# Will this change to a Trainium2 kernel pass its check?

The kernel runs 3 model parts in a row (tinystar, lstm, stablelm) on the 8 cores of one Trainium2 chip. It is written with Tile and Bass and kept as a source tree under src/, which a build step joins into one file. The check builds it, runs it in the instruction-level simulator with the race detector on, and compares the outputs with a reference. The source before the change passes.

## The change

~~~diff
--- a/src/duet.py
+++ b/src/duet.py
@@ -83,15 +83,18 @@
     def turned_mix(self, half):
         return lambda s: self.decode.turn(s, half)
     def ahead(self):
-        return {0: {FORGET: (self.warm(3),)}, 2: {FORGET: (self.own_rows(1),), IN: (self.first_rows(1),)}, 5: {FORGET: (self.weigh(1),)},
+        return {0: {FORGET: (self.warm(3),)}, 1: {IN: (self.release,)}, 2: {FORGET: (self.own_rows(1),), IN: (self.first_rows(1),)}, 5: {FORGET: (self.weigh(1),)},
                 7: {FORGET: (self.taken(1),), CELL: (self.total(0), self.total(1)), OUT: (self.turned_mix(0), self.turned_mix(1))}}
+    def release(self, s):
+        s.early(s.act, self.ls.xsend)
+        s.hand(s.act, self.ls.xsend)
     def turned(self, s):
         heads.turned(s, self.arena, self.c, self.sl)
     def pieces(self):
         low, high, y0, y1 = (0, 1), (2, 3), list(self.outputs.y0.values()), self.outputs.y1
         return (
-            (self.second_drive, self.pump(2), self.warm(4), self.turn(9)),
-            (self.own_inputs(0), self.pump(2), self.drive(1, low + high), self.own_rows(0), self.first_rows(0), self.drive(2, low), self.decode.prepare,
+            (self.second_drive, self.pump(2), self.drive(1, low), self.warm(2), self.turn(9)),
+            (self.own_inputs(0), self.pump(2), self.drive(1, high), self.own_rows(0), self.first_rows(0), self.drive(2, low), self.decode.prepare,
              self.turn(3), self.stored(y0[0])),
             (self.pump(3), self.drive(2, high), self.drive(3, low + high), self.warm(4, 7), self.own_inputs(1), self.fold(1), self.own_inputs(2)),
             (self.pump(2), self.turned, self.fold(2), self.qkv(0), self.qkv(1), self.rotate, self.stored(y0[1])),
@@ -109,17 +112,15 @@
         store = lambda *ns: [lambda: out.store_tokens(*ns)]
         mixes = [lambda h=h: self.exchange.gather(sl.mixall[h][:].rearrange("p r u b -> p r (u b)"), sl.mixt[h][:].rearrange("p u b -> p (u b)"))
                  for h in range(2)]
-        ahead = {2: [lambda: self.exchange.gather(sl.x[:], ls.first[:])], 7: mixes}
-        inputs = lambda i: [lambda: start.send_inputs(ls, self.exchange, i)]
-        behind = (inputs(1) + first(0), inputs(2) + first(1) + store(0), [], first(2) + store(1), first(3, 0), first(4) + store(2, 3), first(5) + store(4),
-                  self.rows_sent(1) + store(5) + [lambda i=i: out.store_rows(i, act=True) for i in range(2)])
+        ahead = {1: [lambda: start.send_inputs(ls, self.exchange, 2)], 2: [lambda: self.exchange.gather(sl.x[:], ls.first[:])], 7: mixes}
+        behind = (first(0), first(1) + store(0), [], first(2) + store(1), first(3, 0), first(4) + store(2, 3), first(5) + store(4),
+                  store(5) + [lambda: out.store_rows(0, act=True)])
         return [(ahead.get(n, []), b) for n, b in enumerate(behind)]
-    def rows_sent(self, *pairs):
-        return [lambda: self.exchange.to_first(*(self.outputs.rows(self.ls, i) for i in pairs))]
     def run(self, outputs):
         self.outputs = outputs
         lanes, arena, c, ls, sl, ahead = self.lanes, self.arena, self.c, self.ls, self.sl, self.ahead()
-        start.send_inputs(ls, self.exchange, 0)
+        for i in range(2):
+            start.send_inputs(ls, self.exchange, i)
         with Section(lanes, "start_state") as s:
             start.start_state(s, arena, c, ls)
             for n in (1, 2):
@@ -137,10 +138,11 @@
             output.run(lanes, arena, sl, half)
         with Section(lanes, "rows") as s:
             self.own_rows(7)(s)
-        rows = [outputs.rows(ls, *at) for at in ((2,), (3, 0), (3, 1))]
+        rows = [outputs.rows(ls, *at) for at in ((1,), (2,), (3, 0), (3, 1))]
         last = [(sl.y2all[half][part], sl.y2[half][part], lambda r, half=half, part=part: sl.y2all[half][part, r, :], range(8))
                 for half, part in enumerate((slice(0, 64), slice(64, 128)))]
-        self.exchange.to_first(*rows[:2], *last, rows[2], settle=ls.y0[:])
+        self.exchange.to_first(*rows[:3], *last, rows[3], settle=ls.y0[:])
+        outputs.store_rows(1, act=True)
         for at in ((2,), (3, 0), (3, 1)):
             outputs.store_rows(*at)
         for half in range(2):
--- a/src/lstm/config.py
+++ b/src/lstm/config.py
@@ -3,7 +3,7 @@
 FT = 6
 FIRST_I, PER = 32, 12
 IN, FORGET, CELL, OUT = range(4)
-AHEAD = (2, 4, 2)
+AHEAD = (2, 2, 4)
 def sent(n):
     i = 0
     while n >= AHEAD[i]:
~~~

## Review

The diff changes src/duet.py in ahead, pieces, the list behind and run, and sets AHEAD to (2, 2, 4) in src/lstm/config.py. This look asks how src/duet.py defines drive, pump, release's callers and the order in which the pieces and the sends are issued.

~~~text
$ cat -n src/duet.py | sed -n '1,80p'
1	from src.common import norm
2	from src.common.order import Section
3	from src.common.types import Act
4	from src.common.warm import warm
5	from src.lstm import cell, project, start, steps
6	from src.lstm.config import CELL, FORGET, IN, OUT
7	from src.stablelm import attend, heads, load, output
8	class Early:
9	    def __init__(self, lanes, arena, c, ls, sl, keys, ins, vectors):
10	        self.arena, self.c, self.ls, self.sl, self.keys, self.ins, self.lane = arena, c, ls, sl, keys, ins, vectors
11	    def vectors(self, s):
12	        load.small(s, self.ins, self.sl, self.lane)
13	    def columns(self, s):
14	        load.columns(s, self.arena, self.c, self.sl, 4)
15	    def hidden(self, s):
16	        self.keys.turn(s, 20)
17	    def wait(self, s):
18	        heads.shift(s, self.arena, self.c, self.sl, 0, 4)
19	        heads.fold(s, self.sl, 0)
20	    def hand_over(self, s, ready):
21	        start.turned(s, self.arena, self.c, self.ls, ready)
22	class Duet:
23	    def __init__(self, lanes, arena, c, ls, sl, keys, stream, exchange):
24	        self.lanes, self.arena, self.c, self.ls, self.sl, self.stream, self.exchange = lanes, arena, c, ls, sl, stream, exchange
25	        self.keys, self.decode, self.own = keys, attend.Decode(lanes.nc, arena, c, sl), lanes.dma()
26	    def turn(self, n):
27	        return lambda s: self.keys.turn(s, n)
28	    def pump(self, n, behind=False):
29	        def piece(s):
30	            if behind:
31	                s.sp.wait(s.dve, s.dve.n)
32	            self.stream.pump(s, n, 2)
33	        return piece
34	    def drive(self, i, quarters, step=(0, 1)):
35	        return lambda s: cell.drive(s, self.arena, self.ls, i, quarters, step)
36	    def second_drive(self, s):
37	        self.drive(0, range(4), (1,))(s)
38	    def fold(self, n):
39	        return lambda s: heads.fold(s, self.sl, n)
40	    def warm(self, n, bank=5):
41	        def piece(s):
42	            warm(s, self.arena, bank, self.c.ident[:], self.ls.w_back[:, 0, :], n)
43	            s.done(s.pe, self.c.ident)
44	        return piece
45	    def stored(self, *tensors):
46	        return lambda s: s.hold(s.dve, s.stated + 1, *tensors)
47	    def own_inputs(self, i):
48	        return lambda s: project.own_columns(s, self.c, self.ls, s.dve, i)
49	    def own_rows(self, *steps):
50	        def piece(s):
51	            for i, n in enumerate(steps):
52	                project.rows(s, self.arena, self.c, self.ls, n, 7 - i % 2, s.dve if i % 2 else s.act)
53	        return piece
54	    def first_rows(self, n):
55	        return lambda s: project.first_rows(s, self.arena, self.ls, n, 6)
56	    def own_columns(self, s):
57	        load.own_input(s, self.c, self.sl, self.own)
58	    def qkv(self, part):
59	        return lambda s: heads.project(s, self.arena, self.c, self.sl, part)
60	    def rotate(self, s):
61	        heads.rotate(s, self.sl)
62	    def queries(self, s):
63	        heads.spread(s, self.arena, self.c, self.sl, self.decode)
64	    def new_scores(self, s):
65	        heads.new_scores(s, self.arena, self.sl)
66	    def scores(self, g):
67	        return lambda s: self.decode.scores(s, g)
68	    def rows(self, *groups):
69	        return lambda s: self.decode.rows(s, *groups)
70	    def weigh(self, g):
71	        return lambda s: self.decode.weigh(s, g)
72	    def spread(self, g):
73	        return lambda s: self.decode.spread(s, g)
74	    def mixed(self, g):
75	        return lambda s: self.decode.mix(s, g)
76	    def taken(self, half):
77	        def piece(s):
78	            self.decode.take(s, 2 * half)
79	            self.decode.take(s, 2 * half + 1)
80	        return piece
~~~

Lines 34 to 37 show that drive calls cell.drive, lines 28 to 33 that pump calls stream.pump, and lines 47 to 55 show own_inputs and own_rows in project. The use of xsend and the run order were not shown. This look, from the hunks, asks in which order sections, sends and stores run after line 80.

~~~text
$ cat -n src/duet.py | sed -n '81,155p'
81	    def total(self, half):
82	        return lambda s: self.decode.total(s, half)
83	    def turned_mix(self, half):
84	        return lambda s: self.decode.turn(s, half)
85	    def ahead(self):
86	        return {0: {FORGET: (self.warm(3),)}, 2: {FORGET: (self.own_rows(1),), IN: (self.first_rows(1),)}, 5: {FORGET: (self.weigh(1),)},
87	                7: {FORGET: (self.taken(1),), CELL: (self.total(0), self.total(1)), OUT: (self.turned_mix(0), self.turned_mix(1))}}
88	    def turned(self, s):
89	        heads.turned(s, self.arena, self.c, self.sl)
90	    def pieces(self):
91	        low, high, y0, y1 = (0, 1), (2, 3), list(self.outputs.y0.values()), self.outputs.y1
92	        return (
93	            (self.second_drive, self.pump(2), self.warm(4), self.turn(9)),
94	            (self.own_inputs(0), self.pump(2), self.drive(1, low + high), self.own_rows(0), self.first_rows(0), self.drive(2, low), self.decode.prepare,
95	             self.turn(3), self.stored(y0[0])),
96	            (self.pump(3), self.drive(2, high), self.drive(3, low + high), self.warm(4, 7), self.own_inputs(1), self.fold(1), self.own_inputs(2)),
97	            (self.pump(2), self.turned, self.fold(2), self.qkv(0), self.qkv(1), self.rotate, self.stored(y0[1])),
98	            (self.own_columns, self.pump(2), self.queries, self.scores(0), self.pump(1), self.rows(0), self.new_scores, self.scores(1), self.weigh(0),
99	             self.rows(1)),
100	            (self.pump(2), self.scores(2), self.scores(3), self.rows(2), self.spread(0), self.rows(3), self.weigh(2), self.qkv(2), self.mixed(0), self.weigh(3),
101	             self.spread(1), self.stored(*y0[2:4])),
102	            (self.pump(3), self.mixed(1), self.spread(2), self.own_rows(3), self.spread(3), self.mixed(2), self.taken(0), self.decode.new_share, self.mixed(3),
103	             self.stored(y0[4])),
104	            (self.own_rows(2, 4, 5, 6), self.stored(y0[5], y1[0])),
105	        )
106	    def sends(self):
107	        ls, sl, out = self.ls, self.sl, self.outputs
108	        first = lambda n, *rows: [lambda: self.exchange.to_first(*(out.rows(ls, i) for i in rows), kept=[out.tokens(ls, n)])]
109	        store = lambda *ns: [lambda: out.store_tokens(*ns)]
110	        mixes = [lambda h=h: self.exchange.gather(sl.mixall[h][:].rearrange("p r u b -> p r (u b)"), sl.mixt[h][:].rearrange("p u b -> p (u b)"))
111	                 for h in range(2)]
112	        ahead = {2: [lambda: self.exchange.gather(sl.x[:], ls.first[:])], 7: mixes}
113	        inputs = lambda i: [lambda: start.send_inputs(ls, self.exchange, i)]
114	        behind = (inputs(1) + first(0), inputs(2) + first(1) + store(0), [], first(2) + store(1), first(3, 0), first(4) + store(2, 3), first(5) + store(4),
115	                  self.rows_sent(1) + store(5) + [lambda i=i: out.store_rows(i, act=True) for i in range(2)])
116	        return [(ahead.get(n, []), b) for n, b in enumerate(behind)]
117	    def rows_sent(self, *pairs):
118	        return [lambda: self.exchange.to_first(*(self.outputs.rows(self.ls, i) for i in pairs))]
119	    def run(self, outputs):
120	        self.outputs = outputs
121	        lanes, arena, c, ls, sl, ahead = self.lanes, self.arena, self.c, self.ls, self.sl, self.ahead()
122	        start.send_inputs(ls, self.exchange, 0)
123	        with Section(lanes, "start_state") as s:
124	            start.start_state(s, arena, c, ls)
125	            for n in (1, 2):
126	                heads.shift(s, arena, c, sl, n, 1 + n)
127	            c.table(s, Act.Exp)
128	        for n, (pieces, sends) in enumerate(zip(self.pieces(), self.sends())):
129	            steps.run(lanes, arena, c, ls, n, self.stream, self.exchange, pieces, sends, ahead.get(n, {}))
130	            if n == 2:
131	                with Section(lanes, "statistics") as s:
132	                    heads.statistics(s, sl)
133	                norm.power(lanes, c, sl, self.exchange.cc.last_trigger)
134	                with Section(lanes, "centre") as s:
135	                    heads.centre(s, sl)
136	        for half in range(2):
137	            output.run(lanes, arena, sl, half)
138	        with Section(lanes, "rows") as s:
139	            self.own_rows(7)(s)
140	        rows = [outputs.rows(ls, *at) for at in ((2,), (3, 0), (3, 1))]
141	        last = [(sl.y2all[half][part], sl.y2[half][part], lambda r, half=half, part=part: sl.y2all[half][part, r, :], range(8))
142	                for half, part in enumerate((slice(0, 64), slice(64, 128)))]
143	        self.exchange.to_first(*rows[:2], *last, rows[2], settle=ls.y0[:])
144	        for at in ((2,), (3, 0), (3, 1)):
145	            outputs.store_rows(*at)
146	        for half in range(2):
147	            outputs.store_last(sl.y2all[half], half)
~~~

Line 51 to 55 and the hunks leave open where xsend is allocated and who writes it. This look, from release in the diff, asks where xsend, sent, AHEAD, early, hand and send_inputs are defined and used over the whole of src.

~~~text
$ grep -rnE 'xsend|\bsent\(|AHEAD|\.early\(|\.hand\(|def early|def hand|send_inputs|first_rows|w_back|FIRST_I|\bPER\b' src
src/duet.py:20:    def hand_over(self, s, ready):
src/duet.py:42:            warm(s, self.arena, bank, self.c.ident[:], self.ls.w_back[:, 0, :], n)
src/duet.py:54:    def first_rows(self, n):
src/duet.py:55:        return lambda s: project.first_rows(s, self.arena, self.ls, n, 6)
src/duet.py:86:        return {0: {FORGET: (self.warm(3),)}, 2: {FORGET: (self.own_rows(1),), IN: (self.first_rows(1),)}, 5: {FORGET: (self.weigh(1),)},
src/duet.py:94:            (self.own_inputs(0), self.pump(2), self.drive(1, low + high), self.own_rows(0), self.first_rows(0), self.drive(2, low), self.decode.prepare,
src/duet.py:113:        inputs = lambda i: [lambda: start.send_inputs(ls, self.exchange, i)]
src/duet.py:122:        start.send_inputs(ls, self.exchange, 0)
src/tinystar/config.py:11:GROUPS, PER = 3, 4
src/tinystar/project.py:6:from src.tinystar.config import B_A, B_KV, B_Q, E, G_A, KT, PARTS, PER, ROWS, SCALE
src/tinystar/project.py:40:    s.hand(s.dve, p.kv)
src/tinystar/project.py:51:            dst = p.qt[0:E, h // PER, :].rearrange("p (m h i) -> p m h i", h=PER, i=ROWS)[:, :, h % PER, :]
src/tinystar/ffn.py:34:            s.hand(s.act, p.x32)
src/tinystar/ffn.py:71:        s.hand(lane, p.part)
src/tinystar/ffn.py:89:            s.hand(lane, p.ht)
src/tinystar/ffn.py:102:        s.hand(s.act, p.hid)
src/tinystar/attend.py:5:from src.tinystar.config import E, GROUPS, JT, PER, ROWS, upper
src/tinystar/attend.py:112:        out, ident = ps.rearrange("p (h m i) -> p m h i", h=PER, i=ROWS), self.c.ident[:].rearrange("p (h i) -> p h i", i=ROWS)
src/tinystar/attend.py:118:        heads = [upper(4 * g + h) for h in range(PER)]
src/schedule.py:9:from src.lstm.config import AHEAD, STEPS
src/schedule.py:17:SENDS = 2 + 2 * 2 + len(AHEAD) + STEPS + 6 + 1 + STEPS // 2 + 1 + 2 + 2 + 1
src/schedule.py:30:    w_back, w_in, h0a, h0b, c0, b_in, b_out, w_own = lstm_load.loads(ins, c, ls)
src/schedule.py:34:    return [*first, *second[:3], w_back, w_in, h0a, h0b, b_in, b_out, w_own, *second[3:], c0, *w_k, *keys[:12], *w_q, *keys[12:15], *w_v,
src/common/norm.py:22:    s.hand(s.dve, p.rstd, t, p.mv)
src/common/stream.py:16:        s.hand(s.pe, *tensors)
src/common/stream.py:49:            s.hand(lane, load.tensor)
src/common/order.py:45:    def hand(self, lane, *tensors, skip=0):
src/common/order.py:48:        self.hand(lane, *tensors)
src/common/order.py:52:        self.early(self.sp, *tensors)
src/common/order.py:53:    def early(self, lane, *tensors):
src/lstm/config.py:4:FIRST_I, PER = 32, 12
src/lstm/config.py:6:AHEAD = (2, 4, 2)
src/lstm/config.py:7:def sent(n):
src/lstm/config.py:9:    while n >= AHEAD[i]:
src/lstm/config.py:10:        n, i = n - AHEAD[i], i + 1
src/lstm/start.py:4:from src.lstm.config import AHEAD, FIRST_I, KT, PER, SEQS
src/lstm/start.py:6:    out = p.xsend[:].rearrange("p s f b -> p f s b")
src/lstm/start.py:11:        src = ps.rearrange("p (f i) -> p f i", i=P)[:, :, FIRST_I:].rearrange("p f (s b) -> p f s b", b=PER)
src/lstm/start.py:13:        s.hand(lane, p.xsend)
src/lstm/start.py:18:def send_inputs(p, exchange, i):
(102 lines in all)
~~~

The grep shows xsend at src/lstm/start.py lines 6 and 13, AHEAD in src/schedule.py line 9 and src/lstm/config.py line 6; src/duet.py line 129 shows that ahead and sends go to steps.run. This look asks where steps.run, in src/lstm/steps.py, places the ahead pieces and sends relative to sections.

~~~text
$ cat -n src/lstm/steps.py | sed -n '1,60p'
1	from src.common.order import Section
2	from src.lstm import cell
3	def run(lanes, arena, c, p, n, stream, exchange, pieces, sends, ahead):
4	    i, t = divmod(n, 2)
5	    with Section(lanes, f"step{n}") as s:
6	        s.early(s.pe, arena.pairs[cell.PAIR[i]])
7	        s.early(s.act, p.gate, p.prod, arena.pairs[cell.PAIR[i]])
8	        s.early(s.dve, p.gate, p.prod, *p.cell, p.send[t])
9	        state = p.state[n - 1] if n else p.h0t
10	        if n == 0:
11	            for q in cell.ORDER:
12	                cell.back(s, arena, p, 0, 0, q, state)
13	        def add(q):
14	            for piece in ahead.get(q, ()):
15	                piece(s)
16	            if n == 0:
17	                cell.drive(s, arena, p, 0, (q,), (0,))
18	                return s.pe.n
19	            return s.pe.mark(cell.back(s, arena, p, i, t, q, state))
20	        cell.advance(s, arena, p, i, t, add)
21	        s.give(p.w_back.name, s.pe)
22	        s.done(s.pe, p.w_back, state, arena.pairs[cell.PAIR[i]])
23	        s.stated = s.dve.n - 1
24	        stream.behind(s, s.dve, s.stated)
25	        for piece in pieces:
26	            piece(s)
27	    for send in sends[0]:
28	        send()
29	    exchange.gather(p.state[n][:], p.send[t][:])
30	    for send in sends[1]:
31	        send()
~~~

The preceding results named src/lstm/start.py lines 4 to 18 as the code that fills xsend and sends the inputs. This look asks which lanes write xsend, what send_inputs sends and what it waits on.

~~~text
$ cat -n src/lstm/start.py | sed -n '1,70p'
1	from src.common import moves
2	from src.common.types import Act, P
3	from src.lstm import cell
4	from src.lstm.config import AHEAD, FIRST_I, KT, PER, SEQS
5	def turned(s, arena, c, p, ready):
6	    out = p.xsend[:].rearrange("p s f b -> p f s b")
7	    for h, (lane, first, n) in enumerate(((s.act, 0, 4), (s.dve, 4, 2))):
8	        s.pe.wait(*ready[h])
9	        ps = arena.bank16(6 + h)[:, 0:n * P]
10	        k = moves.turn(s, c, ps, [p.y0[:, f * P:(f + 1) * P] for f in range(first, first + n)])
11	        src = ps.rearrange("p (f i) -> p f i", i=P)[:, :, FIRST_I:].rearrange("p f (s b) -> p f s b", b=PER)
12	        moves.copy_after(s, lane, out[:, first:first + n], src, (s.pe, k))
13	        s.hand(lane, p.xsend)
14	        s.done(lane, arena.pairs[3])
15	    for lane, _ in ready:
16	        s.done(lane, p.y0)
17	    s.done(s.pe, p.y0, c.ident, arena.pairs[3])
18	def send_inputs(p, exchange, i):
19	    first, n = sum(AHEAD[:i]), AHEAD[i]
20	    exchange.gather(p.xt[i][:], p.xsend[:, first:first + n].rearrange("p n f b -> p (n f b)"))
21	def start_state(s, arena, c, p):
22	    nc = s.lanes.nc
23	    ps = arena.bank16(4)
24	    n = moves.turn(s, c, ps, [p.h0[k // 4][:, k % 4 * P:(k % 4 + 1) * P] for k in range(KT)], slice(0, SEQS))
25	    by_core = lambda t: t.rearrange("p k (r b) -> p k r b", r=8)
26	    natural = lambda t: t.rearrange("p (k b r) -> p k r b", r=8, b=PER)
27	    moves.copy_after(s, s.dve, by_core(p.h0t[:]), natural(ps[:, 0:KT * SEQS]), (s.pe, n))
28	    s.hand(s.dve, p.h0t)
29	    ps = arena.bank16(5)
30	    nc.tensor.transpose(ps[:, 0:SEQS], p.c0[:], c.ident[0:SEQS, 0:SEQS])
31	    n = s.pe.mark(nc.tensor.transpose(ps[:, SEQS:SEQS + 4], p.b_in[:], c.ident[0:4, 0:4]))
32	    moves.copy_after(s, s.act, by_core(p.cell[0][:].unsqueeze(1)), natural(ps[:, 0:SEQS]), (s.pe, n))
33	    for q in range(4):
34	        s.act.mark(nc.scalar.activation(p.b_gate[:, q:q + 1], ps[:, SEQS + q:SEQS + q + 1], Act.Copy, scale=cell.inner(q)))
35	    cell.fold(s, p)
36	    s.done(s.pe, *p.h0, p.c0, p.b_in, c.ident, arena.pairs[2])
37	    s.done(s.dve, arena.pairs[2])
38	    s.done(s.act, p.cell[0], p.b_gate, arena.pairs[2])
~~~

The grep named src/common/order.py lines 45 to 53 for hand and early, which release in the diff calls. This look asks what each does with a tile, its release and the lane that waits.

~~~text
$ cat -n src/common/order.py | sed -n '1,80p'
1	class Lane:
2	    def __init__(self, engine, sem):
3	        self.engine, self.sem, self.n, self.seen = engine, sem, 0, {}
4	    def mark(self, inst, by=1):
5	        inst.then_inc(self.sem, by)
6	        self.n += by
7	        return self.n
8	    def wait(self, other, n):
9	        if n > self.seen.get(other, 0):
10	            self.engine.wait_ge(other.sem, n)
11	            self.seen[other] = n
12	    def wait_self(self):
13	        self.wait(self, self.n)
14	class Lanes:
15	    def __init__(self, tc, dmas):
16	        nc = tc.nc
17	        self.tc, self.nc = tc, nc
18	        self.spare = [tc.alloc_semaphore(f"dma{i}") for i in range(dmas)]
19	        self.pe = Lane(nc.tensor, tc.alloc_semaphore("lane_pe"))
20	        self.act = Lane(nc.scalar, tc.alloc_semaphore("lane_act"))
21	        self.dve = Lane(nc.vector, tc.alloc_semaphore("lane_dve"))
22	        self.pool = Lane(nc.gpsimd, tc.alloc_semaphore("lane_pool"))
23	        self.sp = Lane(nc.sync, None)
24	        self.dmas = []
25	    def dma(self):
26	        lane = Lane(None, self.spare.pop(0))
27	        self.dmas.append(lane)
28	        return lane
29	class Section:
30	    def __init__(self, lanes, name):
31	        self.lanes, self.name, self.keys, self.credits, self.arrivals = lanes, name, {}, {}, {}
32	        self.ends, self.hands, self.banks, self.started = {}, [], {}, []
33	        self.pe, self.act, self.dve, self.pool, self.sp = lanes.pe, lanes.act, lanes.dve, lanes.pool, lanes.sp
34	    def _all(self):
35	        return [self.pe, self.act, self.dve, self.pool, self.sp, *self.lanes.dmas]
36	    def __enter__(self):
37	        for lane in self._all():
38	            lane.n, lane.seen = 0, {}
39	        self.guard = self.lanes.tc.tile_critical(name=self.name, done=self.keys)
40	        self.guard.__enter__()
41	        return self
42	    def done(self, lane, *tensors):
43	        self.banks.update({(lane, t.name): (lane.n, t) for t in tensors if t.name.startswith("banks")})
44	        self.ends.setdefault(lane, {}).update((t.name, t) for t in tensors if not t.name.startswith("banks"))
45	    def hand(self, lane, *tensors, skip=0):
46	        self.hands.append((lane, lane.n + skip, tensors))
47	    def alone(self, c, lane, *tensors):
48	        self.hand(lane, *tensors)
49	        lane.mark(lane.engine.copy(c.spark[:], c.minus_half[:]) if lane is self.act else lane.engine.engine_nop())
50	    def hold(self, lane, n, *tensors):
51	        self.hands.append((lane, n, tensors))
52	        self.early(self.sp, *tensors)
53	    def early(self, lane, *tensors):
54	        lane.engine.clobber_nop([lane.engine.lower_ap(t[:]) for t in tensors])
55	    def give(self, what, lane, n=None):
56	        self.credits.setdefault(what, []).append((lane, lane.n if n is None else n))
57	    def claim(self, lane, *what):
58	        for one in what:
59	            for other, n in self.credits.pop(one, ()):
60	                lane.wait(other, n)
61	    def arrived(self, lane, tensor):
62	        for dma, n in self.arrivals.get(tensor.name, ()):
63	            lane.wait(dma, n)
64	    def load(self, lane, out, in_, *tensors, engine=None, run=None):
65	        cap = {"max_dma_last_dim": run} if run else {}
66	        n = lane.mark((engine or self.lanes.nc.sync).dma_start(out=out, in_=in_, **cap), 16)
67	        if tensors:
68	            self.done(lane, *tensors)
69	        return n
70	    def __exit__(self, *args):
71	        if args[0] is None:
72	            for (lane, _), (n, bank) in self.banks.items():
73	                self.keys.setdefault((lane.sem, n), []).append(bank[:])
74	            for lane, n, tensors in self.hands:
75	                self.keys.setdefault((lane.sem, min(n, lane.n)), []).extend(t[:] for t in tensors)
76	            for lane in self._all():
77	                if lane.n:
78	                    self.keys.setdefault((lane.sem, lane.n), []).extend(t[:] for t in self.ends.get(lane, {}).values())
79	        return self.guard.__exit__(*args)
~~~

Lines 34 to 37 of src/duet.py call cell.drive, and the diff moves half of drive(1) from the pieces of step 1 into those of step 0. This look asks which bytes drive reads and which banks it writes in src/lstm/cell.py.

~~~text
$ cat -n src/lstm/cell.py | sed -n '1,75p'
1	from src.common.types import P, Act, Alu
2	from src.lstm.config import CELL, FORGET, FT, IN, KT, OUT, SEQS, sent
3	PAIR = (0, 1, 0, 2)
4	ORDER = (FORGET, IN, CELL, OUT)
5	def gate(arena, i, t, q):
6	    bank = t if q in (FORGET, CELL) else 1 - t
7	    return arena.bank(2 * PAIR[i] + bank)[:, q * SEQS:(q + 1) * SEQS]
8	def inner(q):
9	    return 1.0 if q == CELL else 0.5
10	def fold(s, p):
11	    both = p.w_in[:, 0:2, :]
12	    s.dve.mark(s.lanes.nc.vector.tensor_tensor(both, both, p.w_in[:, FT:KT, :], Alu.add))
13	    s.hand(s.dve, p.w_in)
14	def drive(s, arena, p, i, quarters, steps=(0, 1)):
15	    nc = s.lanes.nc
16	    s.claim(s.pe, ("gates", PAIR[i]))
17	    for q in quarters:
18	        for t in steps:
19	            out = gate(arena, i, t, q)
20	            for k in range(FT):
21	                last = nc.tensor.matmul(out, lhsT=p.w_in[:, k, q * P:(q + 1) * P], rhs=p.inputs(2 * i + t, k), start=i > 0 and q == IN and k == 0,
22	                                        stop=False, skip_group_check=True)
23	    s.pe.mark(last)
24	    s.done(s.pe, p.w_in, *(p.xt[sent(2 * i + t)[0]] for t in steps), arena.pairs[PAIR[i]])
25	def back(s, arena, p, i, t, q, state):
26	    for k in range(KT):
27	        last = s.lanes.nc.tensor.matmul(gate(arena, i, t, q), lhsT=p.w_back[:, k, q * P:(q + 1) * P], rhs=state[:, k, :],
28	                                        start=i + t == 0 and q in (FORGET, IN) and k == 0, stop=k == KT - 1, skip_group_check=True)
29	    return last
30	def advance(s, arena, p, i, t, add):
31	    nc = s.lanes.nc
32	    old, new = p.cell[t], p.cell[1 - t]
33	    over = {CELL: FORGET, OUT: IN}
34	    read = {}
35	    for q in ORDER:
36	        if q in over:
37	            s.pe.wait(s.act, read[over[q]])
38	        s.act.wait(s.pe, add(q))
39	        read[q] = s.act.mark(nc.scalar.activation(p.gate[:, q, :], gate(arena, i, t, q), Act.Tanh, bias=p.b_gate[:, q:q + 1], scale=inner(q)))
40	        if q == IN:
41	            s.dve.wait(s.act, read[FORGET])
42	            s.dve.mark(nc.vector.scalar_tensor_tensor(p.prod[:, 1, :], p.gate[:, FORGET, :], 1.0, old[:], Alu.add, Alu.mult))
43	        if q == CELL:
44	            s.dve.wait(s.act, read[q])
45	            s.dve.mark(nc.vector.scalar_tensor_tensor(p.prod[:, 0, :], p.gate[:, IN, :], 1.0, p.gate[:, q, :], Alu.add, Alu.mult))
46	            s.dve.wait_self()
47	            summed = s.dve.mark(nc.vector.tensor_tensor(p.prod[:, 1, :], p.prod[:, 0, :], p.prod[:, 1, :], Alu.add))
48	    s.give(("gates", PAIR[i]), s.act)
49	    s.done(s.act, arena.pairs[PAIR[i]])
50	    s.act.wait(s.dve, summed)
51	    n = s.act.mark(nc.scalar.activation(p.prod[:, 0, :], p.prod[:, 1, :], Act.Tanh, scale=0.5))
52	    s.dve.wait(s.act, read[OUT])
53	    s.dve.mark(nc.vector.tensor_scalar(p.gate[:, OUT, :], p.gate[:, OUT, :], 0.5, 0.5, Alu.mult, Alu.add))
54	    s.dve.wait_self()
55	    s.dve.mark(nc.vector.tensor_scalar(new[:], p.prod[:, 1, :], 0.5, None, Alu.mult))
56	    s.dve.wait(s.act, n)
57	    s.hand(s.act, p.gate, p.prod)
58	    s.done(s.act, p.b_gate)
59	    s.dve.mark(nc.vector.tensor_tensor(p.send[t][:], p.gate[:, OUT, :], p.prod[:, 0, :], Alu.mult))
60	    s.hand(s.dve, p.send[t])
61	    s.dve.mark(nc.vector.engine_nop())
62	    s.hand(s.dve, p.gate, p.prod, *p.cell)
~~~

src/duet.py line 94 puts drive(2, low) in the section of step 1, src/lstm/steps.py lines 25 to 28 run sends[0] after that section, and src/lstm/cell.py line 21 reads inputs 4 and 5 for it. This look asks how the names xt, inputs and sent in src are defined.

~~~text
$ grep -rnE '\bxt\b|\.inputs|def inputs|\bsent\b|xsend|return i|n - AHEAD|def own_columns|def first_rows' src/lstm
src/lstm/config.py:7:def sent(n):
src/lstm/config.py:10:        n, i = n - AHEAD[i], i + 1
src/lstm/config.py:11:    return i, n
src/lstm/start.py:6:    out = p.xsend[:].rearrange("p s f b -> p f s b")
src/lstm/start.py:13:        s.hand(lane, p.xsend)
src/lstm/start.py:20:    exchange.gather(p.xt[i][:], p.xsend[:, first:first + n].rearrange("p n f b -> p (n f b)"))
src/lstm/project.py:5:from src.lstm.config import FT, KT, PER, SEQS, sent
src/lstm/project.py:7:def own_columns(s, c, p, lane, i):
src/lstm/project.py:9:    src = p.xt[i][:].rearrange("p r (n f b) -> p n f r b", f=FT, b=PER)[:, :, bass.ds(c.pid % FT, 1)]
src/lstm/project.py:14:    s.done(lane, p.xt[i])
src/lstm/project.py:23:    i, at = sent(n)
src/lstm/project.py:35:def first_rows(s, arena, p, n, bank):
src/lstm/cell.py:2:from src.lstm.config import CELL, FORGET, FT, IN, KT, OUT, SEQS, sent
src/lstm/cell.py:21:                last = nc.tensor.matmul(out, lhsT=p.w_in[:, k, q * P:(q + 1) * P], rhs=p.inputs(2 * i + t, k), start=i > 0 and q == IN and k == 0,
src/lstm/cell.py:24:    s.done(s.pe, p.w_in, *(p.xt[sent(2 * i + t)[0]] for t in steps), arena.pairs[PAIR[i]])
src/lstm/plan.py:3:from src.lstm.config import AHEAD, FT, HID, KT, PER, SEQS, STEPS, sent
src/lstm/plan.py:5:    def inputs(self, n, k):
src/lstm/plan.py:6:        i, at = sent(n)
src/lstm/plan.py:7:        return self.xt[i][:].rearrange("p r (n f b) -> p n f r b", f=FT, b=PER)[:, at, k]
src/lstm/plan.py:10:        self.xt = [early.take(f"ls_xt{i}", [P, 8, n * FT * PER], BF16) for i, n in enumerate(AHEAD)]
src/lstm/plan.py:25:        self.xsend = act.take("ls_xsend", [P, STEPS, FT, PER], BF16)
~~~

Lines 18 to 20 of src/lstm/start.py show that send_inputs(i) gathers into xt[i]. Still open is how the library treats a tile that is read before a first write, as xt[2] likely would be. This look asks where lib handles such reads.

~~~text
$ grep -rnE '[Uu]ninit|unwritten|never written|before (it|being|any).*(written|write)|not written|without.*(write|writer)|read.before|no writer' lib/concourse
(library or docs, not printed)
~~~

src/lstm/config.py lines 7 to 11 and src/lstm/plan.py lines 5 to 10 map inputs 4 and 5 to xt[2] under AHEAD (2, 2, 4). The lib grep pointed to src-independent lines 453 to 465 of bass_interp_rust.pyi: unwritten reads raise by default. This look asks what gather issues and waits on.

~~~text
$ grep -rnE 'def gather|def _?send|def to_first|SENDS|last_trigger|peer|remote|class Exchange|wait_ge|class Pool|def take' src
src/duet.py:76:    def taken(self, half):
src/duet.py:106:    def sends(self):
src/duet.py:133:                norm.power(lanes, c, sl, self.exchange.cc.last_trigger)
src/tinystar/ffn.py:94:    exchange.to_peer(p.htx[l][:], p.ht[:])
src/tinystar/ffn.py:111:    exchange.to_peer(p.partx[:], p.part[:])
src/schedule.py:17:SENDS = 2 + 2 * 2 + len(AHEAD) + STEPS + 6 + 1 + STEPS // 2 + 1 + 2 + 2 + 1
src/schedule.py:48:    with Exchange(tc, SENDS, buffers) as exchange:
src/common/arena.py:15:    def take(self, name, shape, dtype):
src/common/stream.py:27:    def take(self):
src/common/order.py:10:            self.engine.wait_ge(other.sem, n)
src/common/exchange.py:2:from concourse.replica_groups import get_cc_xor_peer_info
src/common/exchange.py:5:class Exchange:
src/common/exchange.py:17:    def gather(self, every, mine, pattern="R p f -> S p R f", hold=False):
src/common/exchange.py:20:        inc = self.cc.remote_dma_broadcast_einops(every, mine, remote_sem=sem, repeat=pattern)
src/common/exchange.py:22:    def to_peer(self, other, mine):
src/common/exchange.py:26:            peer = get_cc_xor_peer_info(arm.logical, 2)
src/common/exchange.py:27:            self.cc.remote_dma(other, mine, remote_sem=sem, pid=peer.peer_pid, routing_id=peer.peer_routing_id, dma_engine_mask=peer.peer_dma_mask)
src/common/exchange.py:28:        self.cc.wait_inc(sem, get_cc_xor_peer_info(0, 2).peer_dma_mask.bit_count(), acquire=[other])
src/common/exchange.py:29:    def to_first(self, *sends, kept=(), settle=None):
src/common/exchange.py:33:        peers = [get_cc_xor_peer_info(r, r) for r in range(CORES)]
src/common/exchange.py:36:            peer = get_cc_xor_peer_info(arm.logical, r)
src/common/exchange.py:40:                    self.cc.remote_dma(slot(r), mine, remote_sem=sem, pid=peer.peer_pid, routing_id=peer.peer_routing_id,
src/common/exchange.py:41:                                       dma_engine_mask=peer.peer_dma_mask, local_sem=own)
src/common/exchange.py:43:                    self.cc.wait_inc(sem, sum(peers[q].peer_dma_mask.bit_count() for q in cores), acquire=[every])
src/common/exchange.py:45:                self.cc.wait_inc(self.own, peer.peer_dma_mask.bit_count(), acquire_for_writing=[settle], block_collective=True)
src/lstm/start.py:18:def send_inputs(p, exchange, i):
src/stablelm/attend.py:103:    def take(self, s, g):
~~~

The definition grep named src/lstm/plan.py lines 5 to 25 for xt and xsend. This look asks in which arenas xt and xsend lie and which tiles are taken beside them.

~~~text
$ cat -n src/lstm/plan.py | sed -n '1,50p'
1	from src.common.types import BF16, F32, P
2	from src.common.norm import STATS
3	from src.lstm.config import AHEAD, FT, HID, KT, PER, SEQS, STEPS, sent
4	class Plan:
5	    def inputs(self, n, k):
6	        i, at = sent(n)
7	        return self.xt[i][:].rearrange("p r (n f b) -> p n f r b", f=FT, b=PER)[:, at, k]
8	    def __init__(self, arena):
9	        early = arena.region("act", skip=3072)
10	        self.xt = [early.take(f"ls_xt{i}", [P, 8, n * FT * PER], BF16) for i, n in enumerate(AHEAD)]
11	        act = arena.region("act", skip=12 * 1024)
12	        self.state = [act.take(f"ls_state{i}", [P, KT, SEQS], BF16) for i in range(STEPS)]
13	        h0t = act.at
14	        self.h0t = act.take("ls_h0t", [P, KT, SEQS], BF16)
15	        at = h0t
16	        self.xown = []
17	        for i, n in enumerate(AHEAD):
18	            self.xown.append(arena.place(f"ls_xown{i}", [P, n, SEQS], BF16, at))
19	            at += n * SEQS * 2
20	        act = arena.region("act", skip=36 * 1024)
21	        self.send = [act.take(f"ls_send{i}", [P, SEQS], BF16) for i in range(2)]
22	        self.cell = [act.take(f"ls_cell{i}", [P, SEQS], F32) for i in range(2)]
23	        self.gate = act.take("ls_gate", [P, 4, SEQS], F32)
24	        self.prod = act.take("ls_prod", [P, 2, SEQS], F32)
25	        self.xsend = act.take("ls_xsend", [P, STEPS, FT, PER], BF16)
26	        self.y1 = [act.take(f"ls_y1{i}", [SEQS, 2, P], BF16) for i in range(3)] + [act.take(f"ls_y13{i}", [SEQS, 1, P], BF16) for i in range(2)]
27	        self.y0 = arena.region("act", skip=46080).take("y0", [P, FT * P], BF16)
28	        const = arena.region("const", skip=11 * 1024)
29	        self.w_own = const.take("ls_w_own", [P, KT, P], BF16)
30	        self.b_out = const.take("ls_b_out", [P, P], BF16)
31	        self.b_in = const.take("ls_b_in", [4, P], BF16)
32	        self.b_gate = const.take("ls_b_gate", [P, 4], F32)
33	        self.natural = const.take("ls_natural", [SEQS, SEQS], BF16)
34	        raw = arena.region("raw")
35	        self.w_in = raw.take("ls_w_in", [P, KT, 4 * P], BF16)
36	        self.w_back = raw.take("ls_w_back", [P, KT, 4 * P], BF16)
37	        keys = arena.region("keys", skip=60 * 1024 + P)
38	        self.h0 = [keys.take(f"ls_h0{i}", [SEQS, HID // 2], BF16) for i in range(2)]
39	        late = arena.region("ring", skip=62 * 1024)
40	        self.c0 = late.take("ls_c0", [SEQS, P], BF16)
41	        self.first = late.take("ls_first", [P, P // 2 + STATS], F32)
42	    def rows(self, n):
43	        return (self.y1[n // 2], n % 2) if n < STEPS - 2 else (self.y1[n - 3], 0)
~~~

The grep named src/common/exchange.py lines 17 to 20 for gather; plan.py line 10 places xt[2] with n = 4 and gives it no first value. This look asks whether gather takes its destination as written only from its own place in program order, and what orders the peers' writes.

~~~text
$ cat -n src/common/exchange.py | sed -n '1,50p'
1	from concourse import mybir
2	from concourse.replica_groups import get_cc_xor_peer_info
3	from src.common.types import CORES, GROUPS
4	NODE = 128
5	class Exchange:
6	    def __init__(self, tc, sems, buffers):
7	        self.tc, self.used = tc, 0
8	        self.open = tc.collective(replica_groups=GROUPS, shared_outs=buffers, sems=sems)
9	    def __enter__(self):
10	        self.cc = self.open.__enter__()
11	        self.own = self.cc.sems[-1]
12	        return self
13	    def __exit__(self, *args):
14	        if args[0] is None:
15	            assert self.used + 1 == len(self.cc.sems), f"{self.used} sends"
16	        return self.open.__exit__(*args)
17	    def gather(self, every, mine, pattern="R p f -> S p R f", hold=False):
18	        sem = self.cc.sems[self.used]
19	        self.used += 1
20	        inc = self.cc.remote_dma_broadcast_einops(every, mine, remote_sem=sem, repeat=pattern)
21	        self.cc.wait_inc(sem, inc, acquire=[every], block_collective=hold)
22	    def to_peer(self, other, mine):
23	        sem = self.cc.sems[self.used]
24	        self.used += 1
25	        for arm in self.tc.SwitchCoreId([mybir.EngineType.Pool], n=NODE):
26	            peer = get_cc_xor_peer_info(arm.logical, 2)
27	            self.cc.remote_dma(other, mine, remote_sem=sem, pid=peer.peer_pid, routing_id=peer.peer_routing_id, dma_engine_mask=peer.peer_dma_mask)
28	        self.cc.wait_inc(sem, get_cc_xor_peer_info(0, 2).peer_dma_mask.bit_count(), acquire=[other])
29	    def to_first(self, *sends, kept=(), settle=None):
30	        sends = (*kept, *sends)
31	        sems = self.cc.sems[self.used:self.used + len(sends)]
32	        self.used += len(sends)
33	        peers = [get_cc_xor_peer_info(r, r) for r in range(CORES)]
34	        for arm in self.tc.SwitchCoreId([mybir.EngineType.Pool], n=NODE):
35	            r = arm.logical % CORES
36	            peer = get_cc_xor_peer_info(arm.logical, r)
37	            for sem, (every, mine, slot, cores) in zip(sems, sends):
38	                if r in cores:
39	                    own = self.own if any(mine is other[1] for other in kept) else None
40	                    self.cc.remote_dma(slot(r), mine, remote_sem=sem, pid=peer.peer_pid, routing_id=peer.peer_routing_id,
41	                                       dma_engine_mask=peer.peer_dma_mask, local_sem=own)
42	                if r == 0:
43	                    self.cc.wait_inc(sem, sum(peers[q].peer_dma_mask.bit_count() for q in cores), acquire=[every])
44	            if settle is not None:
45	                self.cc.wait_inc(self.own, peer.peer_dma_mask.bit_count(), acquire_for_writing=[settle], block_collective=True)
~~~

exchange.py lines 17 to 21 show that gather acquires its destination at its own place in program order; they show no other order for the peers' writes. Slots balance: three gathers remain, and rows(1) only moves to the last to_first. Still open: banks used by turn(9), and how clobber_nop treats xsend. Does the check report the read of xt[2]?

## Verdict

1. The change sets AHEAD to (2, 2, 4), gathers xt[0] and xt[1] before start_state, and gathers xt[2] in sends[0] of step 1. Half of drive(1) moves into step 0.
2. Before, sent(4) and sent(5) gave xt[1] (inputs 2 to 5), gathered behind step 0. drive(2, low) in step 1 read data that had arrived.
3. Now config.py 7-11 with the new AHEAD puts inputs 4 and 5 in xt[2] (plan.py 5-7). cell.py 21 reads them with the PE in drive(2, low), which the diff leaves in the step 1 pieces.
4. steps.py 25-28 runs those pieces inside the section and sends[0] after it. exchange.py 17-21 acquires xt[2] there. The PE read therefore precedes the arrival in program order, and no wait can cover it. This weighs most: xt[2] is unwritten, a bad read.
5. A peer's write could also meet this read, a possible race. The read likely comes first.
6. drive(1, low) in step 0 reads xt[1], gathered earlier, so its data is in order. The start flag at IN stays first for each bank (cell.py 5-7, 21). Whether turn(9) uses pair 1 was not read and stays open.
7. release clobbers xsend and hands it over early (order.py 45-54). Its effect on the contents was not read and stays open.
8. Semaphore slots balance, since rows(1) moves from one to_first to another (exchange.py 29-32).

Forecast: bad read.

## The check

~~~text
tile_stack_tinystar_lstm_stablelm.py: 35 modules, 1838 lines
E   concourse.bass_interp.WorkerFailure: Worker process crashed during simulation: 1 (exit code 1), 2 (exit code 1), 3 (exit code 1), 4 (exit code 1), 5 (exit code 1), 6 (exit code 1), 7 (exit code 1), 8 (exit code 1)
E   Worker 1 raised RuntimeError: Attempt to read data for sbuf tensor timed_kernel/ls_xt2_146 (id: 59) accessed memory that's uninitialized [len(self.mem_ids) = 195]
E   caused by RuntimeError: in instruction I-3310: OpDebugInfo(OpDebugInfoData { op_name: None, tensorizer_id: None, filename: Some("tile_stack_tinystar_lstm_stablelm.py"), lineno: Some(360), bass_funcname: Some("lstm_cell__drive"), kernel_name: Some("test_tile_stack_tinystar_lstm_stablelm:timed_kernel"), 
E   (The other workers' errors are in this exception's `raised`, and on stderr.)
1 failed
~~~

## Finding the cause

The output names ls_xt2 and lstm_cell__drive, which confirms the read from xt[2]. Still open from the review: the banks of the keys' turn(9), issued after drive(1, low) in step 0. This look asks where src places banks and pairs, and which file holds the keys' turn.

~~~text
$ grep -rnE 'def turn|bank16\(|\.bank\(|pairs\[|def pair' src
src/duet.py:26:    def turn(self, n):
src/duet.py:83:    def turned_mix(self, half):
src/duet.py:91:    def turned(self, s):
src/tinystar/start.py:23:    ps = arena.bank16(6)[:, 0:2 * P]
src/tinystar/start.py:27:    s.done(s.act, p.maskt, arena.pairs[3])
src/tinystar/start.py:28:    s.done(s.pe, arena.pairs[3])
src/tinystar/start.py:60:        s.done(s.pe, arena.pairs[2], c.ident)
src/tinystar/start.py:61:        s.done(s.dve, arena.pairs[2])
src/tinystar/project.py:18:    ends = [norm.turn(s, c, 6 + h, arena.bank16(6 + h), [p.xn[:, k::KT] for k in ks], ready) for h, (_, ks) in enumerate(halves)]
src/tinystar/project.py:24:        ps = arena.bank16(6 + h)
src/tinystar/project.py:36:    out = arena.bank(0)[:, 0:P]
src/tinystar/project.py:41:    s.done(s.dve, arena.pairs[0])
src/tinystar/project.py:42:    s.done(s.pe, p.wkv[l], arena.pairs[0])
src/tinystar/project.py:46:        out = arena.bank(bank)[:, 0:P]
src/tinystar/project.py:59:            s.done(lane, arena.pairs[bank // 2])
src/tinystar/ffn.py:16:    return arena.bank(2 + h)[:, 0:PARTS[h].stop - PARTS[h].start]
src/tinystar/ffn.py:23:    s.done(s.pe, arena.pairs[1])
src/tinystar/ffn.py:32:            s.done(s.dve, arena.pairs[1])
src/tinystar/ffn.py:35:            s.done(s.act, arena.pairs[1])
src/tinystar/ffn.py:39:            s.done(lane, arena.pairs[1])
src/tinystar/ffn.py:57:                last = nc.tensor.matmul(arena.bank(bank)[:, i * P:(i + 1) * P], lhsT=w[:, k, :], rhs=ht[:, k, :], start=k == 0, stop=k == KT - 1)
src/tinystar/ffn.py:64:            counts[side, t] = s.act.mark(nc.scalar.activation(p.hid[:, side, t, :], arena.bank(bank)[:, i * P:(i + 1) * P], Act.Gelu_apprx_tanh,
src/tinystar/ffn.py:68:        out = arena.bank(6 + h)[:, 0:cols.stop - cols.start]
src/tinystar/ffn.py:90:        s.done(s.dve, p.mv, p.rstd, p.xn, p.vec[l], p.x32, pairs[3])
src/tinystar/ffn.py:91:        s.done(s.act, p.vec[l], pairs[3])
src/tinystar/ffn.py:93:        s.done(s.pe, p.xn, c.ident, pairs[3], ups[0])
src/tinystar/ffn.py:105:        s.done(s.act, p.vec[l], pairs[0], pairs[2], pairs[3])
src/tinystar/ffn.py:106:        s.done(s.dve, pairs[3])
src/tinystar/ffn.py:119:        s.done(s.pe, pairs[1])
src/tinystar/attend.py:30:        s, p, high, ps = self.s, self.p, slice(E, P), self.arena.bank16(5)
src/tinystar/attend.py:44:            out = self.arena.bank(bank + b // 4)
src/tinystar/attend.py:50:        ps = self.arena.bank(bank, 2 if m > 1 else 1)
src/tinystar/attend.py:58:        ps = self.arena.bank(3)[E:E + 1, :]
src/tinystar/attend.py:67:    def turn(self, g, unit):
src/tinystar/attend.py:73:        ps = self.arena.bank(bank)[:, 0:len(unit) * width].rearrange("p (j n) -> p j n", n=width)
src/tinystar/attend.py:85:        self.weighed[g, unit] = s.act.mark(self.nc.scalar.activation(p.pt[n % 4][:, 0:cols], self.arena.bank(bank)[:, 0:cols], Act.Exp))
src/tinystar/attend.py:96:                last = nc.tensor.matmul(self.arena.bank(bank)[:, m * P:m * P + E + 1], lhsT=p.pt[n % 4][:, at:at + P], rhs=p.vt[:, j, 0:E + 1],
src/tinystar/attend.py:101:        ps = self.arena.bank(6 + g % 2).rearrange("p (m n) -> p m n", n=P)
src/tinystar/attend.py:111:        ps = self.arena.bank16(3)[0:E, 0:4 * P]
src/tinystar/load.py:33:    ps = arena.bank16(bank)[:, 0:n]
(111 lines in all)
~~~

The output fixes worker 1's crash at the read of ls_xt2. Still open from the review is the meaning of clobber_nop, used by release on xsend. This look asks how lib/concourse describes clobber_nop and whether it voids the bytes.

~~~text
$ grep -rnE clobber_nop lib/concourse
(library or docs, not printed)
~~~

src/lstm/project.py, named by an earlier grep, also reads xt[i] at line 9 and calls sent at line 23. This look asks which xt or xown tiles own_columns, rows and first_rows use for a given step.

~~~text
$ cat -n src/lstm/project.py | sed -n '1,55p'
1	import concourse.bass as bass
2	from src.common import moves
3	from src.common.norm import beside, features
4	from src.common.types import P
5	from src.lstm.config import FT, KT, PER, SEQS, sent
6	FIRST = (slice(0, SEQS), slice(SEQS, P))
7	def own_columns(s, c, p, lane, i):
8	    copy = s.lanes.nc.scalar.copy if lane is s.act else s.lanes.nc.vector.tensor_copy
9	    src = p.xt[i][:].rearrange("p r (n f b) -> p n f r b", f=FT, b=PER)[:, :, bass.ds(c.pid % FT, 1)]
10	    out = p.xown[i][:].rearrange("p n (f r b) -> p n f r b", f=1, r=8)
11	    lane.mark(copy(out, src))
12	    s.give(p.xown[i].name, lane)
13	    s.hand(lane, p.xown[i])
14	    s.done(lane, p.xt[i])
15	    if i == 0:
16	        lane.mark(copy(p.natural[:].rearrange("p (b r) -> p r b", r=8), c.ident[0:SEQS, 0:SEQS].rearrange("p (r b) -> p r b", r=8)))
17	        s.give(p.natural.name, lane)
18	        s.hand(lane, p.natural)
19	        s.done(lane, c.ident)
20	def rows(s, arena, c, p, n, bank, lane):
21	    nc, (y1, t) = s.lanes.nc, p.rows(n)
22	    ps = arena.bank(bank)[0:SEQS, 0:P]
23	    i, at = sent(n)
24	    s.claim(s.pe, bank, p.xown[i].name)
25	    for k in range(KT):
26	        nc.tensor.matmul(ps, lhsT=p.state[n][:, k, :], rhs=p.w_own[:, k, :], start=k == 0, stop=False)
27	    nc.tensor.matmul(ps, lhsT=p.xown[i][:, at, :], rhs=c.ident[:], start=False, stop=False)
28	    k = s.pe.mark(nc.tensor.matmul(ps, lhsT=c.ones[:, 0:SEQS], rhs=p.b_out[:], start=False, stop=True))
29	    s.done(s.pe, p.w_own, p.state[n], p.xown[i], p.b_out, c.ident, c.ones, arena.pairs[bank // 2])
30	    k = moves.copy_after(s, lane, y1[:, t, :], ps, (s.pe, k))
31	    s.give(bank, lane, k)
32	    s.give(("rows", n), lane, k)
33	    s.hand(lane, y1)
34	    s.done(lane, arena.pairs[bank // 2])
35	def first_rows(s, arena, p, n, bank):
36	    nc, part = s.lanes.nc, FIRST[n]
37	    ps = arena.bank(bank)[part, 0:P]
38	    s.claim(s.pe, bank, ("rows", n), p.natural.name)
39	    n = s.pe.mark(nc.tensor.matmul(ps, lhsT=p.natural[:, 0:part.stop - part.start], rhs=p.y1[0][:, n, :], start=True, stop=True))
40	    out = p.first[part, :]
41	    s.give(bank, s.dve, moves.copy_after(s, s.dve, features(out), ps, (s.pe, n)))
42	    s.dve.wait_self()
43	    s.dve.mark(nc.vector.bn_stats(beside(out), features(out)))
44	    s.hand(s.pe, p.y1[0])
45	    s.done(s.pe, p.natural, arena.pairs[bank // 2])
46	    s.hand(s.dve, p.first)
47	    s.done(s.dve, arena.pairs[bank // 2])
~~~

In project.py, line 9 reads xt[i] by the index passed in, and lines 23 and 27 pick xown through sent, which follows AHEAD. The last bank grep was cut off before src/stablelm. This look asks which banks the code there uses, and so whether turn(9) overlaps banks 2 and 3 after drive(1, low).

~~~text
$ grep -rnE 'def turn|bank16\(|\.bank\(|pairs\[|BANK|bank =' src/stablelm
src/stablelm/output.py:8:        ps, pair = arena.bank(2 + 2 * half)[rows, 0:OWN], arena.pairs[1 + half]
src/stablelm/attend.py:22:        nc, p, bank = self.nc, self.p, SCORES[g]
src/stablelm/attend.py:24:        ps = self.arena.bank(bank)[:, 0:P].rearrange("p (h b) -> p h b", b=PER)
src/stablelm/attend.py:38:        s.done(s.pe, p.qx, self.arena.pairs[bank // 2], *p.keys[PARTS * g:PARTS * (g + 1)])
src/stablelm/attend.py:39:    def turned_scores(self, g):
src/stablelm/attend.py:40:        return self.arena.bank(SCORES[g])[:, P:2 * P]
src/stablelm/attend.py:45:            counts.append(moves.copy(s, s.act, p.scores[:, g, :], self.arena.bank(SCORES[g])[:, 0:P]))
src/stablelm/attend.py:46:            s.done(s.act, p.scores, self.arena.pairs[SCORES[g] // 2])
src/stablelm/attend.py:51:            s.done(s.pe, p.scores, self.arena.pairs[SCORES[g] // 2], self.c.ident32)
src/stablelm/attend.py:53:        nc, p, pair = self.nc, self.p, self.arena.pairs[SCORES[g] // 2]
src/stablelm/attend.py:89:        nc, p, bank = self.nc, self.p, MIX[g]
src/stablelm/attend.py:92:        ps = self.arena.bank(bank)[:, 0:8 * PER].rearrange("p (b n) -> p n b", n=8)
src/stablelm/attend.py:102:        s.done(s.pe, p.px[g], self.arena.pairs[bank // 2], *p.values[PARTS * g:PARTS * (g + 1)])
src/stablelm/attend.py:104:        p, pair = self.p, self.arena.pairs[MIX[g] // 2]
src/stablelm/attend.py:105:        src = self.arena.bank(MIX[g])[:, 0:8 * PER].rearrange("p (b h s) -> p s h b", h=HEADS, s=2)
src/stablelm/attend.py:119:        s.give(6, s.dve, regroup(s, p, self.arena.bank(6), p.stat[:, 5, :], p.stat[:, 6, :], 0))
src/stablelm/attend.py:120:        s.done(s.pe, self.arena.pairs[3])
src/stablelm/attend.py:121:        s.done(s.dve, self.arena.pairs[3])
src/stablelm/attend.py:129:        nc, p, pair = self.nc, self.p, self.arena.pairs[0]
src/stablelm/attend.py:134:        ps = self.arena.bank(half)[rows, 0:OWN]
src/stablelm/attend.py:144:    def turn(self, s, half):
src/stablelm/attend.py:145:        p, bank = self.p, 6 + half
src/stablelm/attend.py:146:        out = self.arena.bank16(bank)[:, 0:P]
src/stablelm/attend.py:152:        s.done(s.pe, p.mixb, self.c.ident, self.arena.pairs[3])
src/stablelm/attend.py:154:        s.done(s.dve, p.mixb, self.arena.pairs[3])
src/stablelm/load.py:16:    ps = arena.bank16(bank)[:, 0:n]
src/stablelm/load.py:32:    s.done(s.pe, p.rows, arena.pairs[bank // 2])
src/stablelm/load.py:33:    s.done(s.dve, p.gain, p.shift, p.cs, p.cs16, p.stack, p.place, p.quarter, c.ident, arena.pairs[bank // 2])
src/stablelm/heads.py:12:def turned(s, arena, c, p):
src/stablelm/heads.py:16:        n = moves.turn(s, c, arena.bank16(6 + h), [p.xn[:, k * P:(k + 1) * P] for k in tiles])
src/stablelm/heads.py:18:        moves.copy_after(s, lane, out, arena.bank16(6 + h)[:, 0:len(tiles) * P], (s.pe, n))
src/stablelm/heads.py:21:        s.done(lane, p.ht, arena.pairs[3])
src/stablelm/heads.py:22:    s.done(s.pe, p.xn, c.ident, arena.pairs[3])
src/stablelm/heads.py:25:    ps = arena.bank(bank)[:, 0:2]
src/stablelm/heads.py:40:    s.done(s.pe, w, p.shift, arena.pairs[bank // 2])
src/stablelm/heads.py:41:    s.done(s.dve, p.bias, p.shifted, c.ident, arena.pairs[bank // 2])
src/stablelm/heads.py:55:    ps = arena.bank(bank)[:, 0:OWN]
src/stablelm/heads.py:66:    s.done(s.pe, p.w[n], p.bias, c.ones, arena.pairs[3])
src/stablelm/heads.py:67:    s.done(lane, p.qkv, arena.pairs[3])
src/stablelm/heads.py:98:    ps = arena.bank16(6)[:, 0:2 * P]
(46 lines in all)
~~~

The project.py lines show that own_columns reads xt[i] by the index passed in and rows picks xown through sent. SENDS in src/schedule.py counts the entries of AHEAD. This look asks which file and lines of src mention the act region, where xt lies.

~~~text
$ grep -rnE 'region\("act"' src
src/tinystar/start.py:31:    gap = arena.region("act", skip=36 * 1024).take("gap", [P, 2 * P], F32)
src/tinystar/plan.py:6:        act = arena.region("act")
src/tinystar/plan.py:11:        act = arena.region("act", skip=12 * 1024)
src/tinystar/plan.py:35:        self.tokens = arena.region("act", skip=37 * 1024).take("ts_tokens", [P, D], BF16)
src/tinystar/plan.py:38:        late = arena.region("act", skip=43904)
src/lstm/plan.py:9:        early = arena.region("act", skip=3072)
src/lstm/plan.py:11:        act = arena.region("act", skip=12 * 1024)
src/lstm/plan.py:20:        act = arena.region("act", skip=36 * 1024)
src/lstm/plan.py:27:        self.y0 = arena.region("act", skip=46080).take("y0", [P, FT * P], BF16)
src/stablelm/plan.py:27:        early = arena.region("act")
src/stablelm/plan.py:33:        early = arena.region("act", skip=26112)
src/stablelm/plan.py:37:        early = arena.region("act", skip=26112 + 4 * KB)
src/stablelm/plan.py:42:        assert early.at <= arena.region("act", skip=36 * KB).at
src/stablelm/plan.py:43:        late = arena.region("act", skip=7 * KB)
src/stablelm/plan.py:45:        self.xn = arena.region("act", skip=43904).take("sl_xn", [P, HALF], BF16)
src/stablelm/plan.py:53:        late = arena.region("act", skip=34 * KB)
src/stablelm/plan.py:57:        late = arena.region("act", skip=3 * KB)
~~~

The stablelm lines shown list no turn(9) of the keys, so its banks stay open. src/stablelm/plan.py places further tiles in the act region at skip 7 KB. The source before the change, which passes, has AHEAD = (2, 4, 2). Does the kernel pass when inputs 4 and 5 belong to xt[1] again?

The message names ls_xt2, read uninitialized by an instruction of cell.drive. The change set AHEAD in src/lstm/config.py line 6 to (2, 2, 4), so sent(4) and sent(5) give index 2, and Plan.inputs (src/lstm/plan.py lines 5 to 7) reads xt[2]. drive(2, low) stands in the pieces of step 1 in src/duet.py and reads inputs 4 and 5 there. The gather into xt[2] is in sends[0] of step 1, which src/lstm/steps.py lines 27 to 28 issue after the section that holds those pieces. The matmul thus precedes the gather into xt[2] in program order. With (2, 4, 2), inputs 2 to 5 lie in xt[1], now gathered before start_state, and xt[2] holds inputs 6 and 7, first read by drive(3) in step 2.

~~~diff
--- a/src/lstm/config.py
+++ b/src/lstm/config.py
@@ -3,7 +3,7 @@
 FT = 6
 FIRST_I, PER = 32, 12
 IN, FORGET, CELL, OUT = range(4)
-AHEAD = (2, 2, 4)
+AHEAD = (2, 4, 2)
 def sent(n):
     i = 0
     while n >= AHEAD[i]:
~~~

The kernel likely builds and passes. The read of xt[2] now follows its gather, and the early gathers, the split drive of step 1 and the release of xsend all stay. The remaining risk is the bank use of turn(9) or the effect of the clobber on xsend.

~~~text
tile_stack_tinystar_lstm_stablelm.py: 35 modules, 1838 lines
Relative error of output 0 in the simulator: 4.566e-03
Relative error of output 1 in the simulator: 4.889e-03
Relative error of output 2 in the simulator: 6.002e-03
1 passed
~~~

## Why

With AHEAD = (2, 2, 4) in src/lstm/config.py, sent(4) and sent(5) give index 2, so Plan.inputs in src/lstm/plan.py takes inputs 4 and 5 from ls_xt2. The pieces of step 1 in src/duet.py hold drive(2, low), which reads those inputs, while send_inputs for xt[2] stands in sends[0] of step 1, which src/lstm/steps.py issues after the section with the pieces. The failing run names ls_xt2 as uninitialized, in an instruction of lstm_cell__drive. Restoring (2, 4, 2) alone, with the rest of the change kept, gave a passing run. The runs did not try moving the drive or the gather instead.

In these runs, a drive issued ahead of the gather of the xt tile it reads failed, and the version with each drive issued after that gather held.

Read before the verdict: src/duet.py:1-80, src/duet.py:81-155, src/lstm/steps.py:1-60, src/lstm/start.py:1-70, src/common/order.py:1-80, src/lstm/cell.py:1-75, src/lstm/plan.py:1-50, src/common/exchange.py:1-50.
